# Will this change to a Trainium2 kernel pass its check?

The kernel runs 3 model parts in a row (amd135, samvit, qwen05) on the 8 cores of one Trainium2 chip. It is written with Tile and Bass and kept as a source tree under src/, which a build step joins into one file. The check builds it, runs it in the instruction-level simulator with the race detector on, and compares the outputs with a reference. The source before the change passes.

## The change

~~~diff
--- a/src/amd135/ffn.py
+++ b/src/amd135/ffn.py
@@ -1,9 +1,12 @@
-from src.amd135.config import CHUNKS, EPS, GROUPS
+from src.amd135.config import CHUNKS, EPS, FH, GROUPS
 from src.common import ffn, norm
-from src.common.activate import Gated
+from src.common.env import P
 from src.common.ffn import OTHER, OWN
 from src.common.hidden import Hidden
-ORDER = ((OWN, 0), (OTHER, 0), (OTHER, 1), (OWN, 1))
+from src.common.matmul import HALF
+BLOCKS = FH // P
+PER = HALF // P
+ORDER = [(OWN, b) for b in range(4)] + [(OTHER, b) for b in range(BLOCKS)] + [(OWN, b) for b in range(4, BLOCKS)]
 def run(env, l, talk, xb, window, meanwhile):
     a, pre = env.arena, f"a{l}."
     hT, st = [a[f"{pre}h{i}T"] for i in range(2)], [a[f"{pre}fst{i}"] for i in range(2)]
@@ -18,11 +21,10 @@
     meanwhile()
     env.stream.hold(hT[OTHER][:, 0, :])
     env.stream.open(window)
-    weights = lambda g: [env.stream.get(f"{pre}w_{n}{g}") for n in ("gate", "up")]
-    two = lambda n: [a[f"{pre}{n}{i}"] for i in range(2)]
-    Hidden(env, pre[:-1], ORDER, weights, Gated(env, two("silu"), two("hid"), st), hT, hidT, ((2, 3), (0, 1)), (4, 5)).run()
+    weights = lambda b: [(env.stream.get(f"{pre}w_{n}{b // PER}"), slice(b % PER * P, (b % PER + 1) * P)) for n in ("gate", "up")]
+    Hidden(env, pre[:-1], ORDER, weights, hT, hidT, st).run()
     env.stream.free(*(f"{pre}w_{n}{g}" for g in range(GROUPS) for n in ("gate", "up")))
     down = [env.stream.get(f"{pre}w_down{g}") for g in range(GROUPS)]
-    ffn.finish(env, talk, pre[:-1], xb, hidT, down, (6, 2), last=True)
+    ffn.finish(env, talk, pre[:-1], xb, hidT, st, down, (4, 2), last=True)
     env.stream.free(*(f"{pre}w_down{g}" for g in range(GROUPS)))
 
--- a/src/amd135/plan.py
+++ b/src/amd135/plan.py
@@ -39,8 +39,8 @@
             *(b(f"h{i}T", (P, CHUNKS, P), BF16, (ffn, qkv)[i], ffn) for i in range(2)),
             *(b(f"fst{i}", (P, 16), F32, (ffn, qkv)[i], ffn) for i in range(2)),
             *(b(f"hid{i}T", (P, FH // P, P), BF16, ffn) for i in range(2)),
-            *(b(f"silu{i}", (P, 512), BF16, ffn) for i in range(2)),
-            *(b(f"hid{i}", (P, 512), BF16, ffn) for i in range(2)),
+            *(b(f"bent{i}", (P, P), BF16, ffn) for i in range(2)),
+            *(b(f"{n}{i}", (P, P), F32, ffn) for n in ("gate", "diag", "wide") for i in range(2)),
             b("there", (P, D), F32, ffn),
             b("back", (P, D), F32, qkv, f"a{l + 1}.qkv" if l + 1 < LAYERS else "s.qkv"),
         ]
--- a/src/common/activate.py
+++ b/src/common/activate.py
@@ -1,39 +1,3 @@
-from src.common.env import ACT, ALU
-from src.common.matmul import HALF
 def ready(env, function):
     env.act.activation(env.arena["c.tiny"][:], env.consts.ones[:, :1], function)
-class Gated:
-    def __init__(self, env, silu, hid, scales):
-        self.env, self.silu, self.hid, self.scales = env, silu, hid, scales
-        self.read, self.tiles = [], [*silu, *hid, *scales]
-    def step(self, flow, k, who, g, ps, marks, hid_free):
-        silu, hid, scale = self.silu[k % 2], self.hid[k % 2], self.scales[who][:, 1:2]
-        if k >= 2:
-            flow.wait("act", self.read[k - 2][1])
-        flow.wait("act", marks[0])
-        acted = ("act", flow.mark("act", self.env.act.activation(silu[:], ps[0][:], ACT.Silu, scale=scale)))
-        if hid_free:
-            flow.wait("dve", hid_free)
-        flow.wait("dve", marks[1], acted)
-        mul = self.env.dve.scalar_tensor_tensor(out=hid[:], in0=ps[1][:], scalar=scale, in1=silu[:], op0=ALU.mult, op1=ALU.mult)
-        done = ("dve", flow.mark("dve", mul))
-        self.read.append((acted, done))
-        return done
-class Gelu:
-    def __init__(self, env, pre, hid, bias):
-        self.env, self.pre, self.hid, self.bias = env, pre, hid, bias
-        self.read, self.tiles = [], [*pre, *hid, bias]
-        self.acted = []
-    def step(self, flow, k, who, g, ps, marks, hid_free):
-        pre, hid = self.pre[k % 2], self.hid[k % 2]
-        if k >= 2:
-            flow.wait("dve", self.acted[k - 2])
-        flow.wait("dve", marks[0])
-        add = self.env.dve.tensor_tensor(out=pre[:], in0=ps[0][:], in1=self.bias[:, g * HALF : (g + 1) * HALF], op=ALU.add)
-        self.read.append((("dve", flow.mark("dve", add)),))
-        if hid_free:
-            flow.wait("act", hid_free)
-        flow.wait("act", self.read[k][0])
-        self.acted.append(("act", flow.mark("act", self.env.act.activation(hid[:], pre[:], ACT.Gelu_apprx_tanh))))
-        return self.acted[k]
 
--- a/src/common/ffn.py
+++ b/src/common/ffn.py
@@ -1,18 +1,20 @@
+from src.common.env import ACT, ALU
 from src.common.matmul import project_banks
-from src.common.order import copy_on
 from src.common.routes import WHOLE
 OWN, OTHER = 0, 1
 def share(talk, name, mine, theirs, last=False):
     talk.send(name, lambda r: [(r ^ 1, theirs, mine)], WHOLE, last=last)
     talk.wait(name, WHOLE, [theirs])
-def finish(env, talk, pre, xb, hidT, weights, banks, last):
-    a = env.arena
+def finish(env, talk, pre, xb, hidT, scales, weights, banks, last):
+    a, scale = env.arena, [s[:, 1:2] for s in scales]
     there, back = a[f"{pre}.there"], a[f"{pre}.back"]
     for engine, (cols, ps) in zip(("act", "dve"), project_banks(env, f"{pre}.ps_down", banks[OTHER], hidT[OTHER], weights)):
-        copy_on(env, engine, there[:, cols], ps[:])
+        if engine == "act":
+            env.act.activation(there[:, cols], ps[:], ACT.Copy, scale=scale[OTHER])
+        else:
+            env.dve.tensor_scalar(out=there[:, cols], in0=ps[:], scalar1=scale[OTHER], scalar2=None, op0=ALU.mult)
     share(talk, "y", there[:], back[:], last)
-    out = project_banks(env, f"{pre}.ps_down", banks[OWN], hidT[OWN], weights)
-    for cols, ps in out:
-        env.residual.add(ps[:], cols)
+    for cols, ps in project_banks(env, f"{pre}.ps_down", banks[OWN], hidT[OWN], weights):
+        env.residual.add(ps[:], cols, scale[OWN])
     env.residual.rounded([(slice(None), back)], xb, env.pool)
 
--- a/src/common/hidden.py
+++ b/src/common/hidden.py
@@ -1,59 +1,64 @@
-from src.common.env import BF16, F32, P
-from src.common.matmul import HALF, accumulate
-from src.common.order import alternate
-BLOCKS = HALF // P
+from src.common.env import ACT, ALU, F32, P
+from src.common.ffn import OTHER, OWN
+from src.common.matmul import accumulate
+BANKS = (0, 1, 2, 3, 6)
+LAG = 3
+SPREAD = {3: OWN, 6: OTHER}
 class Hidden:
-    def __init__(self, env, pre, order, weights, activate, hT, hidT, banks, folds):
-        self.env, self.flow, self.order, self.weights, self.activate = env, env.flow, order, weights, activate
-        self.hT, self.hidT = hT, hidT
-        a, n = env.arena, len(weights(0))
-        self.ps = [[a.banks(f"{pre}.psU", b, [P, HALF], F32) for b in pair] for pair in banks]
-        self.psH = [a.banks(f"{pre}.psH", b, [P, BLOCKS, P], BF16) for b in folds]
-        assert all(len(p) == n for p in self.ps)
-        self.products, self.ready, self.folded, self.left = [], [], [], []
+    def __init__(self, env, pre, order, weights, hT, hidT, scales):
+        self.env, self.flow, self.order, self.weights = env, env.flow, order, weights
+        self.hT, self.hidT, self.scales = hT, hidT, scales
+        two = lambda n: [env.arena[f"{pre}.{n}{i}"] for i in range(2)]
+        self.gate, self.bent, self.diag, self.wide = two("gate"), two("bent"), two("diag"), two("wide")
+        self.ps = [env.arena.banks(f"{pre}.psU", b, [P, 2, P], F32) for b in BANKS]
+        self.psS = env.arena.banks(f"{pre}.psS", 7, [P, P], F32)
+        self.products, self.acted, self.done, self.spread = [], [], [], {}
     def run(self):
-        env, tiles = self.env, {}
-        ws = [w for _, g in self.order for w in self.weights(g)]
-        flat = [t for pair in self.ps for t in pair]
+        env, flow, tiles, n = self.env, self.flow, {}, len(self.order)
+        ws = list({id(w): w for _, b in self.order for w, _ in self.weights(b)}.values())
         with env.tc.tile_critical(name="hidden", done=tiles):
-            self.flow.begin()
-            for k in range(len(self.order)):
-                self._step(k)
-            self._fold(len(self.order) - 1)
-            inner = self.activate.tiles
-            shared = [*self.hidT, *self.psH]
-            tiles.update(self.flow.done({"pe": [*self.hT, *ws, *flat, *shared, *inner, env.consts.ident], "act": [*flat, *shared, *inner], "dve": [*flat, *shared, *inner]}))
-    def _step(self, k):
-        who, g = self.order[k]
-        marks = []
-        for i, w in enumerate(self.weights(g)):
-            ps = self.ps[k % 2][i]
-            if k >= 2:
-                self.flow.wait("pe", self.activate.read[k - 2][i])
-            last = accumulate(self.env, ps[:], [(self.hT[who][:, c, :], w[:, c, :]) for c in range(w.shape[1])], last=True)
+            flow.begin()
+            for k in range(n + LAG + 1):
+                if k < n:
+                    self._product(k)
+                if k in SPREAD:
+                    self._spread(SPREAD[k])
+                if 0 <= k - LAG < n:
+                    self._bend(k - LAG)
+                if k > LAG:
+                    self._multiply(k - LAG - 1)
+            inner = [*self.gate, *self.bent, *self.diag, *self.wide, *self.ps, self.psS]
+            pe, dve = [*self.hT, *ws, env.consts.ones, *inner], [env.consts.ident, *self.scales, self.hidT[OWN], *inner]
+            tiles.update(flow.done({"pe": pe, "act": inner, "dve": dve}))
+            last = max(k for k, (who, _) in enumerate(self.order) if who == OTHER)
+            tiles[flow.sems["dve"], self.done[last][1]] = [self.hidT[OTHER][:]]
+    def _product(self, k):
+        who, b = self.order[k]
+        marks, ps = [], self.ps[k % len(BANKS)]
+        if k >= len(BANKS):
+            self.flow.wait("pe", self.done[k - len(BANKS)])
+        for i, (w, cols) in enumerate(self.weights(b)):
+            last = accumulate(self.env, ps[:, i, :], [(w[:, c, cols], self.hT[who][:, c, :]) for c in range(w.shape[1])], last=True)
             marks.append(("pe", self.flow.mark("pe", last)))
-            if i == 0 and k:
-                self._fold(k - 1)
         self.products.append(marks)
-        hid_free = self.folded[k - 2] if k >= 2 else None
-        self.ready.append(self.activate.step(self.flow, k, who, g, self.ps[k % 2], marks, hid_free))
-        if k:
-            self._leave(k - 1)
-    def _fold(self, k):
-        if k >= 2:
-            self.flow.wait("pe", self.left[k - 2])
-        self.flow.wait("pe", self.ready[k])
-        hid, ps = self.activate.hid[k % 2], self.psH[k % 2]
-        for b in range(BLOCKS):
-            last = self.env.pe.transpose(ps[:, b, :], hid[:, b * P : (b + 1) * P], self.env.consts.ident[:])
-        self.folded.append(("pe", self.flow.mark("pe", last)))
-        if k == len(self.order) - 1:
-            self._leave(k)
-    def _leave(self, k):
-        who, g = self.order[k]
-        engine = alternate(k, "act", "dve")
-        self.flow.wait(engine, self.folded[k])
-        out = self.hidT[who][:, g * BLOCKS : (g + 1) * BLOCKS, :]
-        copy = self.env.act.copy if engine == "act" else self.env.dve.tensor_copy
-        self.left.append((engine, self.flow.mark(engine, copy(out, self.psH[k % 2][:]))))
+    def _spread(self, who):
+        env, flow, diag = self.env, self.flow, self.diag[who]
+        scale = self.scales[who][:, 1:2]
+        made = flow.mark("dve", env.dve.tensor_scalar(out=diag[:], in0=env.consts.ident[:], scalar1=scale, scalar2=None, op0=ALU.mult))
+        flow.wait("pe", ("dve", made), *self.spread.values())
+        put = flow.mark("pe", env.pe.matmul(self.psS[:], env.consts.ones[:], diag[:], start=True, stop=True))
+        flow.wait("act", ("pe", put))
+        self.spread[who] = ("act", flow.mark("act", env.act.copy(self.wide[who][:], self.psS[:])))
+    def _bend(self, k):
+        flow, who, gate, bent = self.flow, self.order[k][0], self.gate[k % 2], self.bent[k % 2]
+        flow.wait("dve", self.products[k][0], self.spread[who], *self.acted[k - 2 : k - 1])
+        mul = self.env.dve.tensor_tensor(out=gate[:], in0=self.ps[k % len(BANKS)][:, 0, :], in1=self.wide[who][:], op=ALU.mult)
+        scaled = ("dve", flow.mark("dve", mul))
+        flow.wait("act", scaled, *self.done[k - 2 : k - 1])
+        self.acted.append(("act", flow.mark("act", self.env.act.activation(bent[:], gate[:], ACT.Silu))))
+    def _multiply(self, k):
+        flow, (who, b) = self.flow, self.order[k]
+        flow.wait("dve", self.products[k][1], self.acted[k])
+        mul = self.env.dve.tensor_tensor(out=self.hidT[who][:, b, :], in0=self.ps[k % len(BANKS)][:, 1, :], in1=self.bent[k % 2][:], op=ALU.mult)
+        self.done.append(("dve", flow.mark("dve", mul)))
 
--- a/src/common/residual.py
+++ b/src/common/residual.py
@@ -2,8 +2,9 @@
 class Residual:
     def __init__(self, env, x):
         self.env, self.x, self.due = env, x, None
-    def add(self, term, cols=slice(None)):
-        self.env.dve.tensor_tensor(out=self.x[:, cols], in0=term, in1=self.x[:, cols], op=ALU.add)
+    def add(self, term, cols=slice(None), scale=1.0):
+        x = self.x[:, cols]
+        self.env.dve.scalar_tensor_tensor(out=x, in0=term, scalar=scale, in1=x, op0=ALU.mult, op1=ALU.add)
     def rounded(self, terms, xb, engine):
         x = self.x
         for cols, t in terms:
~~~

## Review

The change drops the Gated and Gelu classes and rewrites Hidden, finish and Residual.add. Which lines over the whole of src/ use Hidden, Gelu, Gated, finish, residual.add, silu, fst or the tile_critical block, so that callers outside the change become visible?

~~~text
$ grep -rnE 'Hidden|Gelu|Gated|finish\(|residual\.add|Residual|silu|fst|tile_critical|psU|psH|psS|activate|copy_on' src
src/qwen05/setup.py:4:from src.common.order import alternate, copy_on
src/qwen05/setup.py:51:            copy_on(env, alternate(h, "dve", "act"), kT[:, b, h * half * P : (h + 1) * half * P], ps[:].rearrange("p n k -> p (n k)"))
src/qwen05/merge.py:1:from src.common.activate import ready
src/qwen05/plan.py:38:        b("silu", (P, FC, SEQS), BF16, "q.ffn"),
src/qwen05/attention.py:1:from src.common.activate import ready
src/qwen05/ffn.py:18:        env.act.activation(a["q.silu"][at], ps["gate"][at], ACT.Silu)
src/qwen05/ffn.py:19:        env.dve.tensor_tensor(out=hidT[at], in0=ps["up"][at], in1=a["q.silu"][at], op=ALU.mult)
src/samvit/setup.py:5:from src.common.order import alternate, copy_on
src/samvit/setup.py:47:            copy_on(env, alternate(k, "act", "dve"), a["s.bias"][:, heads, k, :], ps[:])
src/samvit/merge.py:1:from src.common.activate import ready
src/samvit/merge.py:13:    ready(env, ACT.Gelu_apprx_tanh)
src/samvit/merge.py:19:        env.residual.add(ps[:], cols)
src/samvit/early.py:44:        env.act.activation(self.hid[:], self.pre[:], ACT.Gelu_apprx_tanh)
src/samvit/early.py:61:        with self.env.tc.tile_critical(name=name, done={(sem, 1): [t[:] for t in tiles]}):
src/samvit/attention.py:2:from src.common.activate import ready
src/samvit/attention.py:6:from src.common.order import alternate, copy_on
src/samvit/attention.py:47:        return copy_on(self.env, self.leaver(p), self.pT[p % 2][:], self.psP[p % 2][:])
src/samvit/ffn.py:28:        w, ps = self.env.stream.get(f"s.w_up{g}"), self.env.arena.banks("s.psU", 6 + k % 2, [P, HALF], F32)
src/samvit/ffn.py:37:        self.env.act.activation(self.hid[k % 3][:], pre[:], ACT.Gelu_apprx_tanh)
src/samvit/ffn.py:40:        ps = self.env.arena.banks("s.psH", 5, [P, BLOCKS, P], BF16)
src/samvit/ffn.py:59:            self.env.residual.add(self.sums[i][:], cols)
src/schedule.py:15:from src.common.residual import Residual
src/schedule.py:61:    env.residual = Residual(env, a["x"])
src/schedule.py:86:    targets = [env.arena[f"a{l}.{n}"] for n in (*partner, "v", "qT", "kT", "mixed", "h1T", "fst1", "back")]
src/common/transpose.py:2:from src.common.order import copy_on
src/common/transpose.py:8:    copy_on(env, engine, dst, ps[:])
src/common/transpose.py:13:        copy_on(env, engine, dst[:, blocks.start : blocks.stop, :], ps[:])
src/common/chain.py:24:        with self.env.tc.tile_critical(name=name, done=done):
src/common/stream.py:63:        with env.tc.tile_critical(name=f"load{self.count}", done={(sem, LANDED * len(pieces)): [tile[:]]}):
src/common/stream.py:72:        with self.env.tc.tile_critical(name=f"thin_{load.name}", done={(self.thin[i], LANDED * len(range(i, n, 2))): [tile[:]] for i in range(2)}):
src/common/activate.py:5:class Gated:
src/common/activate.py:6:    def __init__(self, env, silu, hid, scales):
src/common/activate.py:7:        self.env, self.silu, self.hid, self.scales = env, silu, hid, scales
src/common/activate.py:8:        self.read, self.tiles = [], [*silu, *hid, *scales]
src/common/activate.py:10:        silu, hid, scale = self.silu[k % 2], self.hid[k % 2], self.scales[who][:, 1:2]
src/common/activate.py:14:        acted = ("act", flow.mark("act", self.env.act.activation(silu[:], ps[0][:], ACT.Silu, scale=scale)))
src/common/activate.py:18:        mul = self.env.dve.scalar_tensor_tensor(out=hid[:], in0=ps[1][:], scalar=scale, in1=silu[:], op0=ALU.mult, op1=ALU.mult)
src/common/activate.py:22:class Gelu:
src/common/activate.py:37:        self.acted.append(("act", flow.mark("act", self.env.act.activation(hid[:], pre[:], ACT.Gelu_apprx_tanh))))
src/common/order.py:7:def copy_on(env, which, out, in_):
(74 lines in all)
~~~

The list was cut at 40 of 74 lines; it shows src/samvit/merge.py line 19 and src/samvit/ffn.py line 59 calling residual.add without a scale, and src/common/chain.py line 24 opening a tile_critical. Which lines of src/common define the flow with begin, wait, mark and done, the banks function, accumulate and project_banks?

~~~text
$ grep -rnE 'def |^class |tile_critical' src/common
src/common/transpose.py:3:def blocks_to_psum(env, name, bank, src, blocks):
src/common/transpose.py:6:def transpose_plain(env, name, bank, src, dst, n, engine):
src/common/transpose.py:9:def transpose_halves(env, name, banks, src, dst, n):
src/common/transpose.py:16:def transpose_affine(env, name, banks, src, dst, gain, bias, n):
src/common/handover.py:3:def rows_to_root(talk, name, y, gathered):
src/common/handover.py:5:def rows_at_root(gathered, name):
src/common/handover.py:7:def store(env, y, gathered, out):
src/common/chain.py:1:class Chain:
src/common/chain.py:5:    def __init__(self, env, units, turns):
src/common/chain.py:8:    def engine(self, stage, u):
src/common/chain.py:10:    def leaver(self, u):
src/common/chain.py:12:    def go(self, stage, u, *more):
src/common/chain.py:22:    def section(self, name, order, tiles):
src/common/chain.py:24:        with self.env.tc.tile_critical(name=name, done=done):
src/common/norm.py:5:def rms_features(env, name, xb, hT, gain, banks):
src/common/norm.py:7:def rms_squares(env, xb, junk, stats):
src/common/norm.py:10:def rms_scale(env, stats, eps):
src/common/norm.py:14:def ln_features(env, pre, x, gain, bias, eps, banks):
src/common/arena.py:5:def aligned(n, size):
src/common/arena.py:9:class Buf:
src/common/arena.py:16:    def bytes(self):
src/common/arena.py:21:def place(bufs, stages):
src/common/arena.py:38:class Arena:
src/common/arena.py:39:    def __init__(self, sbuf, psum, bufs, stages, limit):
src/common/arena.py:46:    def __getitem__(self, name):
src/common/arena.py:51:    def at(self, name, shape, dtype, offset):
src/common/arena.py:54:    def banks(self, name, first, shape, dtype):
src/common/flow.py:1:class Flow:
src/common/flow.py:2:    def __init__(self, env, name):
src/common/flow.py:7:    def begin(self):
src/common/flow.py:10:    def mark(self, engine, ins):
src/common/flow.py:14:    def wait(self, engine, *marks):
src/common/flow.py:19:    def follow(self, engine, ins):
src/common/flow.py:22:    def done(self, tiles):
src/common/stream.py:10:class Load:
src/common/stream.py:17:    def bytes(self):
src/common/stream.py:22:def matrix(name, w):
src/common/stream.py:24:class Stream:
src/common/stream.py:25:    def __init__(self, env, base, size):
src/common/stream.py:33:    def _fits(self, n):
(116 lines in all)
~~~

The first list leaves open which lines build the flow object and the constants ident and ones, and the shapes and element types of those constants. Which lines over the whole of src/ name them?

~~~text
$ grep -rnE 'Flow\(|flow =|ident\b.*=|ones\b.*=|consts|FH =|HALF =|BLOCKS =|CHUNKS|GROUPS =|EPS =' src
src/qwen05/config.py:2:D, CHUNKS = 896, 7
src/qwen05/config.py:6:PAST, BLOCKS = 2048, 16
src/qwen05/config.py:8:EPS = 1e-6
src/qwen05/config.py:9:ROW = CHUNKS * MINE
src/qwen05/output.py:3:from src.qwen05.config import CHUNKS, HALF_ROW, MINE, SEQS
src/qwen05/output.py:15:    total = parts[:, 0].rearrange("p (c r b) -> p c r b", c=CHUNKS, b=MINE)
src/qwen05/output.py:18:    ps = a.banks("q.psY", 0, [SEQS, CHUNKS, P], BF16)
src/qwen05/output.py:19:    for c in range(CHUNKS):
src/qwen05/output.py:20:        env.pe.transpose(ps[:, c, :], yT[:, c, :], env.consts.ident[:])
src/qwen05/inputs.py:3:from src.qwen05.config import CHUNKS, D, EPS, HALF_ROW, MINE
src/qwen05/inputs.py:10:    ps = a.banks("q.psN", 1, [P, CHUNKS, MINE], F32)
src/qwen05/inputs.py:12:    first = env.pe.matmul(flat(ps), env.consts.ones[:], flat(sq), start=True, stop=True)
src/qwen05/inputs.py:16:    by_token = st.unsqueeze(1).broadcast_to([P, CHUNKS, MINE])
src/qwen05/inputs.py:17:    by_feature = env.columns["q"].some(gain, CHUNKS).unsqueeze(2).broadcast_to([P, CHUNKS, MINE])
src/qwen05/setup.py:50:                    env.pe.transpose(ps[E * k : E * k + E, n, :], raw[:, b, k, (h * half + n) * E : (h * half + n + 1) * E], env.consts.ident[:])
src/qwen05/merge.py:4:from src.qwen05.config import CHUNKS, G, HALF_ROW, MINE
src/qwen05/merge.py:10:    ps = a.banks("q.psO", 0, [P, CHUNKS, MINE], F32)
src/qwen05/merge.py:11:    for m in range(CHUNKS):
src/qwen05/plan.py:4:from src.qwen05.config import BLOCKS, CHUNKS, E, FC, G, HALF_ROW, KV, MINE, PAST, ROW, SEQS
src/qwen05/plan.py:18:        b("sq", (P, CHUNKS, MINE), F32, "q.in", "q.merge"),
src/qwen05/plan.py:20:        b("hT", (P, CHUNKS, MINE), BF16, "q.in", "q.qkv"),
src/qwen05/plan.py:40:        b("part", (P, CHUNKS, SEQS), F32, "q.ffn", "q.out"),
src/qwen05/plan.py:41:        b("parts", (P, CORES, CHUNKS * SEQS), F32, LOADED, "q.out"),
src/qwen05/plan.py:42:        b("yT", (P, CHUNKS, SEQS), BF16, "q.out"),
src/qwen05/plan.py:43:        b("y", (SEQS, CHUNKS, P), BF16, "q.out"),
src/qwen05/attention.py:53:        env.pe.transpose(out, env.arena["q.probs"][:, block * P : (block + 1) * P], env.consts.ident[:])
src/qwen05/attention.py:58:    env.pe.transpose(ps[:], a["q.pn"][:], env.consts.ident[:])
src/qwen05/ffn.py:3:from src.qwen05.config import CHUNKS, FC, HALF_ROW, MINE, SEQS, rows_of
src/qwen05/ffn.py:14:            accumulate(env, ps[n][:m, fc, :], [(w[:, c, fc * P : fc * P + m], hT(c)) for c in range(CHUNKS)])
src/qwen05/ffn.py:21:    out = a.banks("q.ps_down", 4, [P, CHUNKS, SEQS], F32)
src/qwen05/ffn.py:22:    for m in range(CHUNKS):
src/qwen05/qkv.py:3:from src.qwen05.config import CHUNKS, E, G, KV, MINE, half
src/qwen05/qkv.py:14:            accumulate(env, ps[half(k), g, :], [(wq[:, c, cols], hT[:, c, :]) for c in range(CHUNKS)])
src/qwen05/qkv.py:15:    accumulate(env, ps[:, G, :], [(wk[:, c, :], hT[:, c, :]) for c in range(CHUNKS)])
src/qwen05/qkv.py:17:    accumulate(env, psv[:], [(hT[:, c, :], wv[:, c, :]) for c in range(CHUNKS)])
src/samvit/config.py:2:D, CHUNKS = 768, 6
src/samvit/config.py:4:FH = 1536
src/samvit/config.py:5:GROUPS = FH // 512
src/samvit/config.py:6:EPS = 1e-6
src/samvit/setup.py:33:        weight = env.consts.odd[:32, i : i + 1]
(114 lines in all)
~~~

src/common/flow.py opens class Flow at line 1 and its done at line 22, and src/common/arena.py opens place at line 21 and banks at line 54; src/qwen05/inputs.py line 12 also feeds env.consts.ones to a matmul. How does Flow mark, wait and publish its counts?

~~~text
$ cat -n src/common/flow.py | sed -n '1,45p'
1	class Flow:
2	    def __init__(self, env, name):
3	        self.env = env
4	        self.engines = {"pe": env.pe, "act": env.act, "dve": env.dve}
5	        self.sems = {n: env.tc.alloc_semaphore(f"{name}_{n}") for n in self.engines}
6	        self.begin()
7	    def begin(self):
8	        self.count = dict.fromkeys(self.engines, 0)
9	        self.seen = {n: dict.fromkeys(self.engines, 0) for n in self.engines}
10	    def mark(self, engine, ins):
11	        ins.then_inc(self.sems[engine], 1)
12	        self.count[engine] += 1
13	        return self.count[engine]
14	    def wait(self, engine, *marks):
15	        for other, count in marks:
16	            if other != engine and count > self.seen[engine][other]:
17	                self.engines[engine].wait_ge(self.sems[other], count)
18	                self.seen[engine][other] = count
19	    def follow(self, engine, ins):
20	        count = self.mark(engine, ins)
21	        self.engines[engine].wait_ge(self.sems[engine], count)
22	    def done(self, tiles):
23	        return {(self.sems[e], self.count[e]): [t[:] for t in ts] for e, ts in tiles.items()}
~~~

Flow.done gives one final count per engine, wait skips the own engine, and begin resets counts and seen; the lines do not show whether tile_critical accepts a second count on the same semaphore. How does src/common/arena.py place tiles by stage, and what does banks return for psU, psS and ps_down?

~~~text
$ cat -n src/common/arena.py | sed -n '1,70p'
1	from dataclasses import dataclass
2	from src.common.env import BANK, BF16
3	ALIGN, BURST = 32, 256
4	SMALL = 1536
5	def aligned(n, size):
6	    a = BURST if size >= BURST else ALIGN
7	    return -(-n // a) * a
8	@dataclass(frozen=True)
9	class Buf:
10	    name: str
11	    shape: tuple
12	    dtype: object
13	    first: str
14	    last: str
15	    @property
16	    def bytes(self):
17	        n = 2 if self.dtype == BF16 else 4
18	        for d in self.shape[1:]:
19	            n *= d
20	        return aligned(n, n)
21	def place(bufs, stages):
22	    at = {s: i for i, s in enumerate(stages)}
23	    end = lambda b: at[b.last] + (b.bytes <= SMALL)
24	    done, offsets = [], {}
25	    for b in sorted(bufs, key=lambda b: -b.bytes):
26	        lo, hi = at[b.first], end(b)
27	        assert lo <= hi, b
28	        alive = sorted((offsets[o.name], o.bytes) for o in done if at[o.first] <= hi and lo <= end(o))
29	        start = 0
30	        for o, size in alive:
31	            if start + b.bytes <= o:
32	                break
33	            start = max(start, aligned(o + size, b.bytes))
34	        assert b.name not in offsets, b.name
35	        offsets[b.name] = start
36	        done.append(b)
37	    return offsets, aligned(max(offsets[b.name] + b.bytes for b in bufs), BURST)
38	class Arena:
39	    def __init__(self, sbuf, psum, bufs, stages, limit):
40	        self.sbuf, self.psum = sbuf, psum
41	        self.bufs = {b.name: b for b in bufs}
42	        self.offsets, self.top = place(bufs, stages)
43	        self.limit = limit
44	        self.tiles = {}
45	        self.count = 0
46	    def __getitem__(self, name):
47	        if name not in self.tiles:
48	            b = self.bufs[name]
49	            self.tiles[name] = self.sbuf.tile(list(b.shape), b.dtype, name=name.replace(".", "_"), offset=self.offsets[name])
50	        return self.tiles[name]
51	    def at(self, name, shape, dtype, offset):
52	        assert offset >= self.top, (name, offset, self.top)
53	        return self.sbuf.tile(list(shape), dtype, name=name.replace(".", "_"), offset=offset)
54	    def banks(self, name, first, shape, dtype):
55	        self.count += 1
56	        return self.psum.tile(list(shape), dtype, name=f"{name.replace('.', '_')}_{self.count}", offset=first * BANK)
~~~

Arena.__getitem__ caches one SBUF tile per name at a fixed offset, and banks makes a new PSUM tile at first times BANK each time; its lines show no wait of their own, and what Tile orders between psU, psS and ps_down is not shown there. Where does lib/concourse define tile_critical and its done argument?

~~~text
$ grep -rnE 'tile_critical|critical.*done|done.*critical|critical_done|wait_ge\(|def alloc_semaphore|overlap' lib/concourse
(library or docs, not printed)
~~~

The list points to lib/concourse/tile_rust.pyi, with tile_critical declared at line 849, its boundary instructions at line 1127 and alloc_semaphore at line 734. What does the declaration at line 849 say about several done counts on one semaphore and about what waits at entry?

~~~text
$ cat -n lib/concourse/tile_rust.pyi | sed -n '846,924p'
(library or docs, not printed)
~~~

The signature of lib/concourse/tile_rust.pyi line 849 shows done as a map from semaphore and count to access patterns, without its rules; entry waits are not shown. Which pages of docs/ state the rules of tile_critical with done: several counts on one semaphore and tiles named twice?

~~~text
$ grep -rnE 'tile_critical|done=|`done`' docs
(library or docs, not printed)
~~~

The search points to docs/trainium-docs/programming-models/02-tile.md lines 118 to 160; its visible parts say that Tile adds no waits between the instructions of a body, even within one engine, and that a tile listed under more than one key counts as done once every one of those values is reached. What do the lines between say about tiles listed under a lower count?

~~~text
$ cat -n docs/trainium-docs/programming-models/02-tile.md | sed -n '116,172p'
(library or docs, not printed)
~~~

The page shows that Tile adds no waits between the instructions of a body (line 118), and asks that listed tiles be finished at their value and that the body add exactly its largest value (line 168). New _bend waits for products[k][0] while PE may still write ps[:, 1, :] of the same bank. What does lib/concourse/race_detector.pyi near its line 46 say of unordered access without byte overlap?

~~~text
$ cat -n lib/concourse/race_detector.pyi | sed -n '14,86p'
(library or docs, not printed)
~~~

Lines 44 to 49 of that stub name PsumBankConflict: two engines on one bank and quadrant with nothing ordering them, whatever the bytes, count as a race. What values do FH, GROUPS, HALF, BANK and P have, and where are ones, ident and the accumulate helper set, so that the block numbers and the bank of psU can be computed?

~~~text
$ grep -rnE '^FH =|FH, |^(HALF|P|BANK)\b.*=|^[A-Z, ]*(BANK|HALF|GROUPS)[A-Z, ]* = |self\.(ones|ident) =|ones = |ident = |def accumulate|def project_banks|import .*(Gelu|Gated|Hidden)|Hidden\(|Gelu\(|Gated\(' src
src/samvit/config.py:4:FH = 1536
src/samvit/config.py:5:GROUPS = FH // 512
src/samvit/plan.py:5:from src.samvit.config import CHUNKS, D, FH, HEADS
src/samvit/ffn.py:8:BANKS = (7, 7, 6, 6)
src/common/env.py:8:P = 128
src/common/env.py:9:BANK = 2048
src/common/matmul.py:2:HALF = 512
src/common/matmul.py:3:def accumulate(env, out, pairs, last=False):
src/common/matmul.py:12:def project_banks(env, name, bank, hT, weights):
src/amd135/config.py:5:FH = 1024
src/amd135/config.py:6:GROUPS = FH // 512
src/amd135/plan.py:1:from src.amd135.config import CHUNKS, D, FH, GIVEN, HALF_D, LAYERS, MINE
src/amd135/ffn.py:3:from src.common.activate import Gated
src/amd135/ffn.py:5:from src.common.hidden import Hidden
src/amd135/ffn.py:23:    Hidden(env, pre[:-1], ORDER, weights, Gated(env, two("silu"), two("hid"), st), hT, hidT, ((2, 3), (0, 1)), (4, 5)).run()
~~~

FH is 1024, P 128, HALF 512 and BANK 2048, so BLOCKS is 1024 / 128 = 8, PER is 4 and ORDER holds 4 + 8 + 4 = 16 entries; ones and ident were not shown. Does accumulate in src/common/matmul.py put one mark behind each product with no wait between the halves, and which banks does project_banks take?

~~~text
$ cat -n src/common/matmul.py | sed -n '1,30p'
1	from src.common.env import F32, P
2	HALF = 512
3	def accumulate(env, out, pairs, last=False):
4	    pairs = list(pairs)
5	    return [env.pe.matmul(out, l, r, start=i == 0, stop=i == len(pairs) - 1) for i, (l, r) in enumerate(pairs)][-1 if last else 0]
6	def column_groups(width):
7	    return [(c, min(c + HALF, width)) for c in range(0, width, HALF)]
8	def project(env, ps, hT, weights):
9	    chunks = [(w, k) for w in weights for k in range(w.shape[1])]
10	    cols = column_groups(weights[0].shape[2])
11	    return [accumulate(env, ps[:, lo:hi], [(hT[:, c, :], w[:, k, lo:hi]) for c, (w, k) in enumerate(chunks)]) for lo, hi in cols][0]
12	def project_banks(env, name, bank, hT, weights):
13	    out = []
14	    for k, (lo, hi) in enumerate(column_groups(weights[0].shape[2])):
15	        ps = env.arena.banks(name, bank + k, [P, hi - lo], F32)
16	        project(env, ps, hT, [w[:, :, lo:hi] for w in weights])
17	        out.append((slice(lo, hi), ps))
18	    return out
~~~

accumulate lines 3 to 5 issue the matmuls without a wait, so the two halves of a product get two marks with no wait between; project_banks takes the bank and the next, line 15. The SBUF top and the dtypes of ones and ident are open. Does the check report the unordered bank access in _bend?

## Verdict

1. The change puts gate and up of a block into one PSUM tile [P, 2, P] F32: 2 x 128 x 4 = 1024 bytes, inside one BANK of 2048. Before, gate and up had separate banks, so Gated could read gate after marks[0].
2. _product marks each half; accumulate (matmul.py 3-5) adds no wait. Of the two marks, _bend makes DVE wait for products[k][0] alone before it reads half 0, while PE may write half 1 of that bank. _multiply waits for products[k][1] later.
3. For k 0 to 3 and 4 to 6, spread[who] orders the read: its matmul follows products 3 and 6 on PE. For k = 7 no wait helps: PE counts are 8 + 1 + 6 + 1 = 16, so DVE waits for 17 while half 1 ends at 18.
4. race_detector.pyi 44-49 makes this PsumBankConflict, whatever the bytes.
5. Reuse of ps is guarded by done[k - 5], gate by acted[k - 2], bent by done[k - 2], psS by the earlier spread. Each mark is issued before its wait, so no cycle appears there.
6. The lower count for hidT[OTHER] fits 02-tile.md 168, which asks that a tile be finished at its value: its last DVE write makes that count. The down products of OTHER start at bank 2, which psU uses too; Tile likely orders that edge.
7. SBUF top and the types of ones and ident stay open, weighed low. The bank conflict weighs most and likely fires.

Forecast: data race.

## The check

~~~text
tile_stack_amd135_samvit_qwen05.py: 51 modules, 1934 lines
E   concourse.bass_interp.WorkerRaceCondition: Worker process crashed during simulation: 1 (exit code 1), 2 (exit code 1), 3 (exit code 1), 4 (exit code 1), 5 (exit code 1), 6 (exit code 1), 7 (exit code 1), 8 (exit code 1)
E   Worker 1 raised bass_rust.PsumBankConflict: PSUM bank conflict (core 0): DVE READ(a0_psU_40_3071) and the earlier PE WRITE(a0_psU_40_3071) both use PSUM bank 2, partitions 0-31, and nothing orders them: the earlier instruction is PE instruction #542 and engine DVE is only synchronized with PE instructions through #536. Two engines may not access one 2048-byte PSUM bank within the same 32-partition quadrant at the same time, reads included and whether or not their bytes overlap (here partitions 0-127 on PE and 0-127 on DVE): the bank is one single-ported RAM per partition and the hardware does not arbitrate. On trn2 the NEFF runs to completion and NRT reports TRAINIUM_NC_ERROR_TYPE_PSUM_COLLISION (NRT_EXEC_COMPLETED_WITH_ERR, code 1004), a colliding read can return corrupted data and a colliding Activation or DVE write is mostly dropped; measured for every pairing of a PE write, an Activation read or write and a DVE read or write in one block, clean across quadrants and across banks. Order the two with a semaphore wait, or put them on different banks. (neuron-cc's scheduler fences
E   Prior Instruction I-3209 :  PE Matmult out=[dt.float32@a0_psU_40_3071_set+128:[[256, 128], [1, 128]]] in=[dt.bfloat16@a0_h1T_567_set+640:[[768, 128], [1, 128]], dt.bfloat16@a0_w_up0_1862_set+2944:[[3072, 128], [1, 128]]] start_tensor_calc=False stop_tensor_calc=True tile_size=(128, 128) tile_position=(0, 0)  update:S[flow_pe]++1 layer=timed_kernel
E   Current Instruction I-3269 : DVE TensorTensor wait:S[flow_pe]>=49 out=[dt.float32@a0_gate1_3062_set:[[128, 128], [1, 128]]] in=[dt.float32@a0_psU_40_3071_set:[[256, 128], [1, 128]], dt.float32@a0_wide1_3068_set:[[128, 128], [1, 128]]] op=AluOpType.mult  update:S[flow_dve]++1 layer=timed_kernel
E   Prior WRITE AP: PhysicalAccessPattern(ap=[[256, 128], [1, 128]], offset=128, dtype=dt.float32, dynamic_ap_info=None, memref='a0_psU_40_3071', memsetref='a0_psU_40_3071_set', shape_register=None, bass_ap=None)
E   Current READ AP: PhysicalAccessPattern(ap=[[256, 128], [1, 128]], offset=0, dtype=dt.float32, dynamic_ap_info=None, memref='a0_psU_40_3071', memsetref='a0_psU_40_3071_set', shape_register=None, bass_ap=None)
E   Prior Instruction Traceback:
E     File "test_sim_stack_amd135_samvit_qwen05.py", line 1161, in test_tile_stack_amd135_samvit_qwen05
E       _rtest()
E     File "test_sim_stack_amd135_samvit_qwen05.py", line 867, in test_tile_stack_amd135_samvit_qwen05
E       _ret = tile_stack_amd135_samvit_qwen05_kernel(tc, ins, outs)
E     File "src/main.py:17, in tile_stack_amd135_samvit_qwen05_kernel
E       schedule__run(env)
E     File "src/schedule.py:63, in schedule__run
E       schedule__amd_layer(env, 0, amd[0], a["a1.xb"], schedule__first_extras)
E     File "src/schedule.py:95, in schedule__amd_layer
E       amd135_ffn__run(env, l, talk, out, window["hidden"], lambda: extras(env, "hidden"))
E     File "src/amd135/ffn.py:25, in amd135_ffn__run
E       common_hidden__Hidden(env, pre[:-1], amd135_ffn__ORDER, weights, hT, hidT, st).run()
E     File "src/common/hidden.py:23, in run
E       self._product(k)
E     File "src/common/hidden.py:41, in _product
E       last = common_matmul__accumulate(self.env, ps[:, i, :], [(w[:, c, cols], self.hT[who][:, c, :]) for c in range(w.shape[1])], last=True)
E     File "src/common/matmul.py:5, in common_matmul__accumulate
E       return [env.pe.matmul(out, l, r, start=i == 0, stop=i == len(pairs) - 1) for i, (l, r) in enumerate(pairs)][-1 if last else 0]
E   Current Instruction Traceback:
E     File "test_sim_stack_amd135_samvit_qwen05.py", line 1161, in test_tile_stack_amd135_samvit_qwen05
E       _rtest()
E     File "test_sim_stack_amd135_samvit_qwen05.py", line 867, in test_tile_stack_amd135_samvit_qwen05
E       _ret = tile_stack_amd135_samvit_qwen05_kernel(tc, ins, outs)
E     File "src/main.py:17, in tile_stack_amd135_samvit_qwen05_kernel
E       schedule__run(env)
E     File "src/schedule.py:63, in schedule__run
E       schedule__amd_layer(env, 0, amd[0], a["a1.xb"], schedule__first_extras)
E     File "src/schedule.py:95, in schedule__amd_layer
E       amd135_ffn__run(env, l, talk, out, window["hidden"], lambda: extras(env, "hidden"))
E     File "src/amd135/ffn.py:25, in amd135_ffn__run
E       common_hidden__Hidden(env, pre[:-1], amd135_ffn__ORDER, weights, hT, hidT, st).run()
E     File "src/common/hidden.py:27, in run
E       self._bend(k - common_hidden__LAG)
E     File "src/common/hidden.py:55, in _bend
E       mul = self.env.dve.tensor_tensor(out=gate[:], in0=self.ps[k % len(common_hidden__BANKS)][:, 0, :], in1=self.wide[who][:], op=common_env__ALU.mult)
E   (The other workers' errors are in this exception's `raised`, and on stderr.)
1 failed
~~~

## Finding the cause

The check answered yes: DVE with flow_pe>=49 reads half 0 of a0_psU_40_3071 in bank 2 while the PE write to half 1 (offset 128) is unordered, from _bend, line 55, and _product, line 41. Which waits do the lines of _bend, _multiply and _product now in src/ carry?

~~~text
$ cat -n src/common/hidden.py | sed -n '18,64p'
18	        ws = list({id(w): w for _, b in self.order for w, _ in self.weights(b)}.values())
19	        with env.tc.tile_critical(name="hidden", done=tiles):
20	            flow.begin()
21	            for k in range(n + LAG + 1):
22	                if k < n:
23	                    self._product(k)
24	                if k in SPREAD:
25	                    self._spread(SPREAD[k])
26	                if 0 <= k - LAG < n:
27	                    self._bend(k - LAG)
28	                if k > LAG:
29	                    self._multiply(k - LAG - 1)
30	            inner = [*self.gate, *self.bent, *self.diag, *self.wide, *self.ps, self.psS]
31	            pe, dve = [*self.hT, *ws, env.consts.ones, *inner], [env.consts.ident, *self.scales, self.hidT[OWN], *inner]
32	            tiles.update(flow.done({"pe": pe, "act": inner, "dve": dve}))
33	            last = max(k for k, (who, _) in enumerate(self.order) if who == OTHER)
34	            tiles[flow.sems["dve"], self.done[last][1]] = [self.hidT[OTHER][:]]
35	    def _product(self, k):
36	        who, b = self.order[k]
37	        marks, ps = [], self.ps[k % len(BANKS)]
38	        if k >= len(BANKS):
39	            self.flow.wait("pe", self.done[k - len(BANKS)])
40	        for i, (w, cols) in enumerate(self.weights(b)):
41	            last = accumulate(self.env, ps[:, i, :], [(w[:, c, cols], self.hT[who][:, c, :]) for c in range(w.shape[1])], last=True)
42	            marks.append(("pe", self.flow.mark("pe", last)))
43	        self.products.append(marks)
44	    def _spread(self, who):
45	        env, flow, diag = self.env, self.flow, self.diag[who]
46	        scale = self.scales[who][:, 1:2]
47	        made = flow.mark("dve", env.dve.tensor_scalar(out=diag[:], in0=env.consts.ident[:], scalar1=scale, scalar2=None, op0=ALU.mult))
48	        flow.wait("pe", ("dve", made), *self.spread.values())
49	        put = flow.mark("pe", env.pe.matmul(self.psS[:], env.consts.ones[:], diag[:], start=True, stop=True))
50	        flow.wait("act", ("pe", put))
51	        self.spread[who] = ("act", flow.mark("act", env.act.copy(self.wide[who][:], self.psS[:])))
52	    def _bend(self, k):
53	        flow, who, gate, bent = self.flow, self.order[k][0], self.gate[k % 2], self.bent[k % 2]
54	        flow.wait("dve", self.products[k][0], self.spread[who], *self.acted[k - 2 : k - 1])
55	        mul = self.env.dve.tensor_tensor(out=gate[:], in0=self.ps[k % len(BANKS)][:, 0, :], in1=self.wide[who][:], op=ALU.mult)
56	        scaled = ("dve", flow.mark("dve", mul))
57	        flow.wait("act", scaled, *self.done[k - 2 : k - 1])
58	        self.acted.append(("act", flow.mark("act", self.env.act.activation(bent[:], gate[:], ACT.Silu))))
59	    def _multiply(self, k):
60	        flow, (who, b) = self.flow, self.order[k]
61	        flow.wait("dve", self.products[k][1], self.acted[k])
62	        mul = self.env.dve.tensor_tensor(out=self.hidT[who][:, b, :], in0=self.ps[k % len(BANKS)][:, 1, :], in1=self.bent[k % 2][:], op=ALU.mult)
63	        self.done.append(("dve", flow.mark("dve", mul)))
~~~

The lines show _bend, line 54, waiting for products[k][0], _multiply, line 61, waiting for products[k][1], and _product, line 39, waiting for done[k - 5] before a bank is written again. Does the kernel pass once the wait on line 54 takes the mark behind the second half instead?

The message is PsumBankConflict on core 0: DVE reads a0_psU_40_3071 in bank 2 while the PE write to offset 128 of the same tile is unordered. hidden.py now keeps gate and up of a block in one [P, 2, P] F32 tile, 1024 bytes in one 2048-byte bank. _product (lines 40 to 42) marks half 0, then half 1; of these two marks, the new line 54 of _bend waits for products[k][0] alone, beside spread[who] and acted[k - 2]. Products 3 and 6 are followed by the _spread matmuls, which order k = 0 to 6. For k = 7 the PE count before is 14 + 2 = 16, so half 0 is mark 17 and half 1 mark 18; the printed wait of 49 fits an entry count of 32. Before the change gate and up had separate banks.

~~~diff
--- a/src/common/hidden.py
+++ b/src/common/hidden.py
@@ -51,7 +51,7 @@
         self.spread[who] = ("act", flow.mark("act", env.act.copy(self.wide[who][:], self.psS[:])))
     def _bend(self, k):
         flow, who, gate, bent = self.flow, self.order[k][0], self.gate[k % 2], self.bent[k % 2]
-        flow.wait("dve", self.products[k][0], self.spread[who], *self.acted[k - 2 : k - 1])
+        flow.wait("dve", self.products[k][1], self.spread[who], *self.acted[k - 2 : k - 1])
         mul = self.env.dve.tensor_tensor(out=gate[:], in0=self.ps[k % len(BANKS)][:, 0, :], in1=self.wide[who][:], op=ALU.mult)
         scaled = ("dve", flow.mark("dve", mul))
         flow.wait("act", scaled, *self.done[k - 2 : k - 1])
~~~

The check likely passes: DVE then reads either half only after both PE writes to the bank, PE writes the bank again only after done[k - 5], and psS in bank 7 has its own waits. The risk left is a later conflict between ps_down and psU at the section's edge.

~~~text
tile_stack_amd135_samvit_qwen05.py: 51 modules, 1934 lines
Relative error of output 0 in the simulator: 6.333e-03
Relative error of output 1 in the simulator: 7.973e-03
Relative error of output 2 in the simulator: 8.547e-03
1 passed
~~~

## Why

In src/common/hidden.py the change put gate and up into one psU tile of 1024 bytes per partition, inside one 2048-byte PSUM bank. Of a product's two flow_pe marks, _bend waited only for products[k][0], set by the last gate matmul; from k = 7 on, spread[who] no longer covered the up matmuls. The check reported PsumBankConflict on core 0: DVE, waiting for flow_pe>=49, read a0_psU_40_3071 in bank 2, unordered with PE's write at offset 128. The patch changed only that wait to products[k][1]; the check then passed, isolating the cause.

In these versions, reading gate behind its own matmuls but not behind up's matmuls in the same bank failed; what held was up in a separate bank, as before the change, or a wait for the mark behind both halves, as after the patch.

Read before the verdict: src/common/flow.py:1-45, src/common/arena.py:1-70, lib/concourse/tile_rust.pyi:846-924, docs/trainium-docs/programming-models/02-tile.md:116-172, lib/concourse/race_detector.pyi:14-86, src/common/matmul.py:1-30.
